# Will this change to a Trainium2 kernel pass its check?

The kernel runs 3 model parts in a row (glmedge, zamba, falcon3) on the 8 cores of one Trainium2 chip. It is written with Tile and Bass and kept as a source tree under src/, which a build step joins into one file. The check builds it, runs it in the instruction-level simulator with the race detector on, and compares the outputs with a reference. The source before the change passes.

## The change

~~~diff
--- a/src/common/residual.py
+++ b/src/common/residual.py
@@ -9,13 +9,15 @@
 def partial_sums(k):
     k.partials += 1
     return k.arena.tile(PARTIAL, [P, CORES, OWN + 2], BF16, "partial", k.partials)
-def add_parts(k, parts):
-    add, count = k.nc.vector.tensor_tensor, CORES
-    while count > 2:
-        count //= 2
-        add(parts[:, :count, :OWN], parts[:, :count, :OWN], parts[:, count : 2 * count, :OWN], ALU.add)
+def add_parts(k, parts, on_pe=True):
+    if on_pe:
+        bank = k.arena.single("parts")
+        for r in range(CORES):
+            k.nc.tensor.matmul(bank[:, :OWN], k.consts.ident[:], parts[:, r, :OWN], start=r == 0, stop=r == CORES - 1)
+        return bank[:, :OWN]
     total = k.arena.tile(TOTAL, [P, OWN], F32, "total")
-    add(total[:], parts[:, 0, :OWN], parts[:, 1, :OWN], ALU.add)
+    for r in range(1, CORES):
+        k.nc.gpsimd.tensor_tensor(total[:], total[:] if r > 1 else parts[:, 0, :OWN], parts[:, r, :OWN], ALU.add)
     return total[:]
 def send_turned(k, i, x, gain):
     nc = k.nc
--- a/src/falcon3/chain.py
+++ b/src/falcon3/chain.py
@@ -5,7 +5,7 @@
 from src.falcon3.qkv import operand, project
 from src.falcon3.rope import rotate, to_dimensions
 from src.falcon3.scores import attend
-def decode(k, f, x3, after):
+def decode(k, f, x3):
     rows, squares = pick_rows(k, f, x3)
     yield 1500
     send_rows(k, f, rows, squares)
@@ -27,8 +27,6 @@
     mixed = mix(k, f, probs_t, p_new, v_new)
     yield 1000
     k.stream.need("falcon3 out")
-    while not after():
-        yield 200
     project_out(k, f, mixed)
     yield k.exchange.left("falcon3") + 2500
     finish(k, f, x3)
--- a/src/glmedge/finish.py
+++ b/src/glmedge/finish.py
@@ -1,13 +1,14 @@
 from src.common.residual import X2, add_parts, send_turned
 from src.common.types import ALU, BF16, OWN, P, TILES
 def finish(k, g, i):
-    yield k.exchange.left(("a", i)) + (1000, 1000, 3000)[i]
-    total = add_parts(k, k.exchange.a[i][:])
+    yield k.exchange.left(("a", i)) + (2000, 1000, 8000)[i]
+    total = add_parts(k, k.exchange.a[i][:], on_pe=i != 1)
+    yield 4500 if i == 1 else 0
     if i == 0:
         g.all_x2 = k.arena.tile(X2, [P, TILES, OWN], BF16, "x2")
     x2 = g.x2[i] = g.all_x2[:, i, :]
     k.nc.vector.tensor_tensor(x2, total, g.x1[i][:], ALU.add)
-    yield 4000
+    yield (1500, 5500, 2500)[i]
     send_turned(k, i, x2, k.vectors.own("g_a_zamba"))
     if i == TILES - 1:
         yield k.exchange.left(("b", i)) + 3000
--- a/src/schedule.py
+++ b/src/schedule.py
@@ -50,7 +50,6 @@
     loom.weave(mlp.gate_up(k, g, 0, (0, 1)), second)
     z.load_weights()
     loom.until(lambda: last.done and second.done, second, last)
-    z.load_states()
     z.make_constants()
     f.make_constants()
     sides, keys_0 = [], Side(keys.turn_keys(k, f, 0), 8000)
@@ -76,13 +75,15 @@
             sides.append(factor)
         if i < 2:
             loom.weave(mlp.gate_up(k, g, i + 1, (1,)), keys_0, *sides)
+        if i == 0:
+            z.load_states()
     return sides
 def finished(k, g, z, i):
     end = glmedge_finish.finish(k, g, i)
     while i not in g.x2:
         yield next(end)
     after = next(end, 0)
-    yield k.exchange.left(("b", i)) + (1000, 4000, 4000)[i]
+    yield k.exchange.left(("b", i)) + (1000, 2500, 5000)[i]
     yield from inproj.factors(k, z, i)
     if after:
         yield 1000
@@ -96,10 +97,11 @@
         while 0 not in z.x3:
             yield next(end)
         ends.append(Side(end, 8000))
+        yield 1000
         while not turned.done:
             yield 500
         falcon3_rope.spread_zero(k, f)
-        yield from falcon3_chain.decode(k, f, z.x3[0], lambda: z.sent == 3)
+        yield from falcon3_chain.decode(k, f, z.x3[0])
     for i in range(3):
         rest = sides + ends
         if i:
--- a/src/zamba/finish.py
+++ b/src/zamba/finish.py
@@ -8,6 +8,7 @@
     yield k.exchange.left(("a", i)) + (0, 2000, 500)[i]
     factor = z.end_factor(i)
     rstd_of_parts(k, factor[:], sums(k.exchange.a[i][:]), ALL_CHANNELS, EPS)
+    yield 1500
     total = add_parts(k, k.exchange.a[i][:])
     if i == 0:
         z.all_x3 = k.arena.tile(X3, [P, TILES, OWN], BF16, "x3")
~~~

## Review

The change moves add_parts onto the tensor engine or gpsimd, drops the wait on z.sent in decode, and moves load_states later. First question: where does src/ name add_parts, arena.single, load_states, TOTAL and sent?

~~~text
$ grep -rnE 'add_parts|single\(|load_states|TOTAL|\.sent\b|"parts"|partial_sums' src
src/schedule.py:53:    z.load_states()
src/schedule.py:102:        yield from falcon3_chain.decode(k, f, z.x3[0], lambda: z.sent == 3)
src/common/arena.py:59:    def single(self, name, dtype=F32):
src/common/vectors.py:37:        bank = k.arena.single("vectors_t", BF16)[:].rearrange("p (n f) -> p n f", n=8)
src/common/vectors.py:41:        bank = k.arena.single("spread")
src/common/residual.py:8:PARTIAL, TOTAL = Place("partial", 0, 4128, 2), Place("temp_a", 8192)
src/common/residual.py:9:def partial_sums(k):
src/common/residual.py:12:def add_parts(k, parts):
src/common/residual.py:17:    total = k.arena.tile(TOTAL, [P, OWN], F32, "total")
src/common/residual.py:25:    bank = k.arena.single("turned", BF16)[:].rearrange("p (n f) -> p n f", n=8)
src/zamba/mix.py:9:    bank = k.arena.single("val", BF16)
src/zamba/link.py:6:    bank = k.arena.single("cross")[:].rearrange("p (j f) -> p j f", j=4)
src/zamba/inproj.py:17:    bank = k.arena.single("factor_row")
src/zamba/decay.py:26:    sums = k.arena.single("sums")
src/zamba/plan.py:22:        self.sent = 0
src/zamba/plan.py:66:    def load_states(self):
src/zamba/conv.py:5:    bank = k.arena.single("conv")
src/zamba/finish.py:3:from src.common.residual import X3, add_parts
src/zamba/finish.py:11:    total = add_parts(k, k.exchange.a[i][:])
src/zamba/out.py:3:from src.common.residual import partial_sums
src/zamba/out.py:10:    bank = k.arena.single("mix_t", BF16)[:].rearrange("p (n f) -> p n f", n=8)
src/zamba/out.py:14:    partial = z.partial = partial_sums(k)
src/zamba/out.py:26:    z.sent = i + 1
src/glmedge/prologue.py:12:        bank = k.arena.single("x_t", BF16)[:].rearrange("p (n f) -> p n f", n=8)
src/glmedge/mlp.py:3:from src.common.residual import partial_sums
src/glmedge/mlp.py:44:        bank = k.arena.single("hid_t", BF16)[:].rearrange("p (n f) -> p n f", n=8)
src/glmedge/mlp.py:51:    partial = partial_sums(k)
src/glmedge/rope.py:24:    bank = k.arena.single("qk_t", BF16)[:].rearrange("p (n f) -> p n f", n=8)
src/glmedge/finish.py:1:from src.common.residual import X2, add_parts, send_turned
src/glmedge/finish.py:5:    total = add_parts(k, k.exchange.a[i][:])
src/glmedge/attention.py:25:    bank = k.arena.single("probs_t", BF16)[:].rearrange("p (n f) -> p n f", n=8)
src/glmedge/attention.py:30:    mix = k.arena.single("mix")
src/falcon3/mix.py:8:    bank = k.arena.single("fprobs_t", BF16)[:].rearrange("p (n f) -> p n f", n=8)
src/falcon3/mix.py:19:    spread = k.arena.single("p_new")
src/falcon3/mix.py:26:    out = k.arena.single("fmix")[:, : 2 * ROWS].rearrange("p (n r) -> p n r", n=2)
src/falcon3/handover.py:8:    bank = k.arena.single("rows_t", BF16)[:].rearrange("p (n f) -> p n f", n=8)
src/falcon3/handover.py:17:    total = k.arena.single("fsums")
src/falcon3/rope.py:24:    bank = k.arena.single("fqk_t", BF16)[:].rearrange("p (n f) -> p n f", n=8)
src/falcon3/finish.py:6:    bank = k.arena.single("fsum")
src/falcon3/scores.py:8:    new, bank = k.arena.single("new_scores"), k.arena.single("fscores")
(43 lines in all)
~~~

The grep lists the users of add_parts (glmedge/finish.py, zamba/finish.py) and single at arena.py 59. Next question: how does arena.py place tiles and PSUM banks?

~~~text
$ cat -n src/common/arena.py | sed -n '1,80p'
1	from typing import NamedTuple
2	from src.common.types import F32, P
3	REGIONS = {
4	    "gate_up": 49152,
5	    "down": 24576,
6	    "qkv": 16384,
7	    "wo": 8192,
8	    "zin": 37120,
9	    "ring_a": 3 * 4128,
10	    "ring_b": 3 * 4128,
11	    "small_x": 1024,
12	    "const": 4288,
13	    "resid": 6784,
14	    "partial": 2 * 4128,
15	    "temp_a": 9216,
16	    "temp_b": 23072,
17	}
18	BANK = 2048
19	class Place(NamedTuple):
20	    region: str
21	    offset: int
22	    size: int = 0
23	    copies: int = 1
24	    def at(self, i):
25	        return START[self.region] + self.offset + (i % self.copies) * self.size
26	def starts():
27	    at, out = 0, {}
28	    for name, size in REGIONS.items():
29	        assert size % 32 == 0, name
30	        out[name] = at
31	        at += size
32	    return out
33	START = starts()
34	class Arena:
35	    MAIN, SIDE, SINGLE = (0, 2), (4,), (6, 7)
36	    def __init__(self, tc, stack):
37	        self.sbuf = stack.enter_context(tc.sbuf_pool(name="arena", bufs=1))
38	        self.psum = stack.enter_context(tc.psum_pool(name="banks", bufs=1))
39	        self.turn = {self.MAIN: 0, self.SIDE: 0, self.SINGLE: 0}
40	    def tile(self, place, shape, dtype, name, i=0):
41	        width = 4 if dtype == F32 else 2
42	        for n in shape[1:]:
43	            width *= n
44	        end = place.offset + (place.size * place.copies if place.size else width)
45	        assert end <= REGIONS[place.region] and (not place.size or width <= place.size), (name, end, width)
46	        return self.sbuf.tile(list(shape), dtype, name=f"{name}_{i}", offset=place.at(i))
47	    def _banks(self, name, slots, size, dtype):
48	        self.turn[slots] += 1
49	        at = slots[(self.turn[slots] - 1) % len(slots)] * BANK
50	        return self.psum.tile([P, size // (4 if dtype == F32 else 2)], dtype, name=name, offset=at)
51	    def pair(self, name):
52	        self.turn[self.MAIN] += 1
53	        at = self.MAIN[(self.turn[self.MAIN] - 1) % len(self.MAIN)]
54	        return [self.psum.tile([P, 512], F32, name=f"{name}_{n}", offset=(at + n) * BANK) for n in range(2)]
55	    def main(self, n, name):
56	        return self.psum.tile([P, 512], F32, name=name, offset=n * BANK)
57	    def wide(self, name):
58	        return self._banks(name, self.SIDE, 2 * BANK, F32)
59	    def single(self, name, dtype=F32):
60	        return self._banks(name, self.SINGLE, BANK, dtype)
~~~

The earlier grep showed schedule.py calling load_states at line 53 and decode at line 102, without the surrounding order. Question here: in which order does schedule.py weave the chains before and after the lines that the change moves?

~~~text
$ cat -n src/schedule.py | sed -n '1,80p'
1	from concourse import mybir
2	from src.common.weave import Side, drain
3	from src.falcon3 import chain as falcon3_chain, keys, rope as falcon3_rope
4	from src.falcon3.plan import Falcon3
5	from src.glmedge import attention, finish as glmedge_finish, mlp, prologue, qkv, wo
6	from src.glmedge.plan import Glmedge
7	from src.zamba import chain, finish as zamba_finish, inproj, out
8	from src.zamba.plan import Zamba
9	ENGINES = {getattr(mybir.EngineType, name) for name in ("PE", "Activation", "DVE", "Pool", "SP")}
10	def loads(k, g, z, f):
11	    g.load_first()
12	    g.load_rest()
13	    for layer in (g, z, f):
14	        layer.load_vectors()
15	def attention_part(k, g):
16	    loom, due = k.loom, k.exchange.due
17	    loom.weave(prologue.first_norm(k, g, 0))
18	    attend = []
19	    for i in range(3):
20	        norm = Side(prologue.first_norm(k, g, i + 1) if i < 2 else iter(()))
21	        loom.weave(qkv.project(k, g, i), norm, *attend)
22	        drain(norm)
23	        if i == 0:
24	            g.load_own()
25	            k.vectors.load()
26	        attend.append(Side(attention.attend(k, g, i)))
27	    loom.until(lambda: attend[1].done, *attend[:2])
28	    loom.reach(due["a", 0])
29	    k.vectors.turn()
30	    k.stream.release(4)
31	    loom.weave(wo.attention_out(k, g, 0))
32	    norm = Side(wo.second_norm(k, g, 0))
33	    loom.until(lambda: norm.done, norm, attend[2])
34	    k.stream.release(4)
35	    loom.reach(due["a", 1], attend[2])
36	    loom.weave(wo.attention_out(k, g, 1), attend[2])
37	    norm = Side(wo.second_norm(k, g, 1))
38	    loom.until(lambda: norm.done and attend[2].done, norm, attend[2])
39	    def last_tile():
40	        yield from wo.attention_out(k, g, 2, side=True)
41	        yield from wo.second_norm(k, g, 2)
42	    return Side(last_tile())
43	def mlp_part(k, g, z, f, last):
44	    loom = k.loom
45	    first, second = Side(mlp.factor(k, g, 0)), Side(mlp.factor(k, g, 1))
46	    loom.until(lambda: first.done, first)
47	    k.stream.need("gate and up")
48	    k.stream.release(4)
49	    loom.stream.wait = 0
50	    loom.weave(mlp.gate_up(k, g, 0, (0, 1)), second)
51	    z.load_weights()
52	    loom.until(lambda: last.done and second.done, second, last)
53	    z.load_states()
54	    z.make_constants()
55	    f.make_constants()
56	    sides, keys_0 = [], Side(keys.turn_keys(k, f, 0), 8000)
57	    for i in range(3):
58	        turned = Side(mlp.turn_hidden(k, g, i), 3000)
59	        if i < 2:
60	            loom.until(lambda: i + 1 in g.factor_m, *sides)
61	            loom.weave(mlp.gate_up(k, g, i + 1, (0,)), turned, keys_0, *sides)
62	        else:
63	            drain(keys_0)
64	            z.start()
65	            loom.until(lambda: 0 in z.row, *sides)
66	            k.stream.need("values")
67	            loom.weave(inproj.project_steps_and_states(k, z, 0), turned, *sides)
68	            loom.weave(inproj.project_values(k, z, 0, (0, 1)), turned, *sides)
69	        loom.until(lambda: turned.done, turned, *sides)
70	        k.stream.need("down")
71	        k.stream.rate = 190.0
72	        loom.weave(mlp.down(k, g, i), keys_0, *sides)
73	        sides.append(Side(finished(k, g, z, i)))
74	        if i == 0:
75	            factor = Side(mlp.factor(k, g, 2))
76	            sides.append(factor)
77	        if i < 2:
78	            loom.weave(mlp.gate_up(k, g, i + 1, (1,)), keys_0, *sides)
79	    return sides
80	def finished(k, g, z, i):
~~~

The lines so far showed that single alternates banks 6 and 7 (arena.py 35, 59) and that TOTAL lies at temp_a 8192. Question: how do lines 80 onward of schedule.py order finished, the ends and decode?

~~~text
$ cat -n src/schedule.py | sed -n '80,150p'
80	def finished(k, g, z, i):
81	    end = glmedge_finish.finish(k, g, i)
82	    while i not in g.x2:
83	        yield next(end)
84	    after = next(end, 0)
85	    yield k.exchange.left(("b", i)) + (1000, 4000, 4000)[i]
86	    yield from inproj.factors(k, z, i)
87	    if after:
88	        yield 1000
89	        yield from end
90	def zamba_part(k, g, z, f, sides):
91	    loom = k.loom
92	    turned = Side(keys.turn_keys(k, f, 1))
93	    ends, before = [turned], None
94	    def first_output():
95	        end = zamba_finish.finish(k, z, 0, g.x2[0])
96	        while 0 not in z.x3:
97	            yield next(end)
98	        ends.append(Side(end, 8000))
99	        while not turned.done:
100	            yield 500
101	        falcon3_rope.spread_zero(k, f)
102	        yield from falcon3_chain.decode(k, f, z.x3[0], lambda: z.sent == 3)
103	    for i in range(3):
104	        rest = sides + ends
105	        if i:
106	            loom.until(lambda: i in z.row, *rest)
107	            loom.weave(inproj.project_steps_and_states(k, z, i), before, *rest)
108	        first = Side(chain.decays_and_links(k, z, i))
109	        if i:
110	            loom.weave(inproj.project_values(k, z, i, (0, 1)), before, first, *rest)
111	            loom.until(lambda: before.done, before, first, *rest)
112	            k.stream.need("out")
113	            loom.weave(out.project_out(k, z, i - 1), first, *rest)
114	            if i == 2:
115	                k.root.store()
116	            ends.append(Side(first_output() if i == 1 else zamba_finish.finish(k, z, i - 1, g.x2[i - 1])))
117	            rest = sides + ends
118	        loom.weave(inproj.project_values(k, z, i, (2, 3)), first, *rest)
119	        before = Side(chain.values_and_mix(k, z, i))
120	        k.stream.need("gate")
121	        loom.weave(inproj.project_gate(k, z, i), first, before, *rest)
122	        loom.until(lambda: first.done, first, before, *rest)
123	    loom.until(lambda: before.done, before, *ends)
124	    loom.weave(out.project_out(k, z, 2), *ends)
125	    k.root.store()
126	    ends.append(Side(zamba_finish.finish(k, z, 2, g.x2[2])))
127	    loom.until(lambda: all(side.done for side in sides + ends), *sides, *ends)
128	def run(k):
129	    g, z, f = Glmedge(k), Zamba(k), Falcon3(k)
130	    with k.tc.manual_schedule(engines=ENGINES):
131	        loads(k, g, z, f)
132	        sides = mlp_part(k, g, z, f, attention_part(k, g))
133	        f.load_weights()
134	        k.stream.rate = 240.0
135	        zamba_part(k, g, z, f, sides)
136	        k.exchange.close()
~~~

schedule.py 80-136 showed finished and first_output stepping their generators until x2 or x3 is set, and decode waiting for sent before. Question: which memory do the exchange's a and b occupy, and where are its waits defined?

~~~text
$ cat -n src/common/exchange.py | sed -n '1,80p'
1	from src.common.arena import Place
2	from src.common.types import BF16, CORES, F32, OWN, P, TILES, U16
3	ROW = OWN + 2
4	RING_A, RING_B = Place("ring_a", 0, 4128, 3), Place("ring_b", 0, 4128, 3)
5	SMALL = Place("small_x", 0)
6	GROUP = [list(range(CORES))]
7	LANES = 44
8	OPEN = 2
9	LATENCY = 9000
10	def sums(view):
11	    return view[..., OWN:ROW].bitcast(F32)
12	def words(view):
13	    return view.bitcast(U16)
14	class Exchange:
15	    def __init__(self, tc, arena, stack, loom):
16	        nc = tc.nc
17	        self.nc, self.used, self.loom, self.due, self.open = nc, 0, loom, {}, []
18	        self.a = [arena.tile(RING_A, [P, CORES, ROW], BF16, "ring_a", i) for i in range(TILES)]
19	        self.b = [arena.tile(RING_B, [P, CORES, ROW], BF16, "ring_b", i) for i in range(TILES)]
20	        self.small = arena.tile(SMALL, [P, CORES, 64], BF16, "small_x")
21	        self.staged = [nc.dram_tensor(f"staged_{i}", [P, CORES, tiles, OWN], BF16) for i, tiles in enumerate((TILES, TILES - 1))]
22	        self.staged_last = nc.dram_tensor("staged_last", [16, CORES, 2 * OWN], BF16)
23	        into = [t[:] for t in (*self.a, *self.b, self.small, *self.staged, self.staged_last)]
24	        self.cc = stack.enter_context(tc.collective(replica_groups=GROUP, shared_outs=into, sems=LANES))
25	    def lane(self):
26	        self.used += 1
27	        return self.cc.sems[self.used - 1]
28	    def left(self, key):
29	        return max(0, self.due[key] - self.loom.clock)
30	    def _send(self, key, dst, src, **how):
31	        self.due[key] = self.loom.clock + LATENCY
32	        lane, own = self.lane(), self.lane()
33	        inc = self.cc.remote_dma_broadcast_einops(words(dst), words(src), remote_sem=lane, local_sem=own, **how)
34	        self.cc.wait_inc(lane, inc, acquire=[dst])
35	        self.open.append((own, src))
36	        self.close(OPEN)
37	    def close(self, count=0):
38	        while len(self.open) > count:
39	            own, src = self.open.pop(0)
40	            inc = self.nc.gpsimd.remote_dma_broadcast_local_sem_inc
41	            self.cc.wait_inc(own, inc, acquire_for_writing=[src], block_collective=True)
42	    def gather(self, key, dst, src):
43	        self._send(key, dst, src, repeat="R p f -> S p R f")
44	    def scatter(self, key, dst, src):
45	        self._send(key, dst, src, rearrange="R p S f -> S p R f")
46	    def operand(self, i, n):
47	        return self.b[i][:, n // 2, n % 2 * P : n % 2 * P + P]
~~~

exchange.py showed rings a and b with three slots of 4128 bytes and each send followed by wait_inc with acquire on its destination. Hazards so far: TOTAL and banks 6 and 7. Question: which Place objects in src lie in temp_a, and at which offsets?

~~~text
$ grep -rnE 'Place\("' src
src/common/consts.py:4:AT = {name: Place("const", 256 * i) for i, name in enumerate(("ident", "upto", "after", "ones", "hide"))}
src/common/consts.py:5:EPSILONS = Place("const", 256 * len(AT))
src/common/vectors.py:4:RAW, TURNED, ROW, SPREAD = Place("const", 1344), Place("const", 1600), Place("const", 1728), Place("const", 2304)
src/common/vectors.py:5:PAIRS_RAW, PAIRS = Place("const", 4160), Place("const", 4192)
src/common/exchange.py:4:RING_A, RING_B = Place("ring_a", 0, 4128, 3), Place("ring_b", 0, 4128, 3)
src/common/exchange.py:5:SMALL = Place("small_x", 0)
src/common/residual.py:6:X1, ROUNDED, X2, X3 = Place("resid", 0, 1024, TILES), Place("resid", 3072, 512, TILES), Place("resid", 3072), Place("resid", 0)
src/common/residual.py:7:SENT, JUNK = Place("resid", 4608, 544, TILES), Place("resid", 6240)
src/common/residual.py:8:PARTIAL, TOTAL = Place("partial", 0, 4128, 2), Place("temp_a", 8192)
src/zamba/plan.py:6:WZ, WVAL, WBC, WDT, WO = Place("zin", 0), Place("zin", 16384), Place("zin", 32768), Place("zin", 36864), Place("qkv", 0)
src/zamba/plan.py:7:SKIP, FACTORS = Place("const", 3936), Place("const", 4064, 32, TILES)
src/zamba/plan.py:8:U, INTER, TAPS_D, SKIP_D = (Place("temp_b", at) for at in (0, 3872, 14592, 19712))
src/zamba/plan.py:9:VAL_T, GATED = Place("temp_b", 4896), Place("temp_b", 4896)
src/zamba/plan.py:10:PUT, GET = Place("temp_b", 5920, 256, TILES), Place("temp_b", 6688)
src/zamba/plan.py:11:VAL_DT, MIX_T, DECAYED = Place("temp_b", 6944), Place("temp_b", 6944), Place("temp_b", 7968, 1024, 2)
src/zamba/plan.py:12:STEPS, FADE, CROSS = Place("temp_b", 10016), Place("temp_b", 10016), Place("temp_b", 12064)
src/zamba/plan.py:13:FACTOR_ROW, DIAGONAL, DECAYS = Place("temp_b", 12832, 512, 2), Place("temp_b", 13856), Place("temp_b", 14368)
src/zamba/plan.py:14:SILU_Z, SMALL, STATS = Place("temp_b", 20736, 1024, 2), Place("temp_b", 22784, 32, 5), Place("temp_b", 14464, 32, 4)
src/glmedge/plan.py:6:WQ, WK, WV = Place("qkv", 0), Place("qkv", 8192), Place("qkv", 12288)
src/glmedge/plan.py:7:WO, GATE, UP, DOWN = Place("wo", 0), Place("gate_up", 0), Place("gate_up", 24576), Place("down", 0)
src/glmedge/plan.py:8:X, X_OWN = Place("down", 0, 4096, TILES), Place("zin", 32768)
src/glmedge/plan.py:9:COS, SIN, GAIN, GAIN_RAW = (Place("const", at) for at in (3456, 3648, 3840, 3904))
src/glmedge/plan.py:10:STATS, FACTORS = Place("temp_b", 14080, 32, 16), Place("const", 4064, 32, TILES)
src/glmedge/plan.py:11:QK, TURNED_QK, BY_COS, BY_SIN = (Place("temp_b", at) for at in (0, 1536, 2304, 3072))
src/glmedge/plan.py:12:V, K_T, Q_T = Place("temp_b", 3840, 256, TILES), Place("temp_b", 4608), Place("temp_b", 5376, 512, 2)
src/glmedge/plan.py:13:PROBS, PROBS_T, MIXED = Place("temp_b", 6400, 1536, 2), Place("temp_b", 9472, 1536, 2), Place("temp_b", 12544, 512, TILES)
src/glmedge/plan.py:14:SILU, HID, HID_T = Place("temp_a", 0, 768, 2), Place("temp_a", 1536, 768, 4), Place("temp_a", 4608, 1536, 2)
src/falcon3/plan.py:5:WQ, WK, WV, WO = Place("gate_up", 0), Place("gate_up", 16384), Place("gate_up", 24576), Place("gate_up", 32768)
src/falcon3/plan.py:6:VALUES, KEYS_T = Place("down", 0), (Place("wo", 0), Place("down", 16384))
src/falcon3/plan.py:7:SEL, SEL_X, BY_ROW = Place("const", 3968), Place("const", 4000), Place("const", 4224)
src/falcon3/plan.py:8:KEYS = Place("temp_b", 0, 2048, 4), Place("temp_a", 0, 2048, 4)
src/falcon3/plan.py:9:BY_COS, BY_SIN, TURNED, V_NEW, PART = (Place("temp_a", at) for at in (0, 1024, 2048, 2560, 0))
src/falcon3/plan.py:10:Q_SPREAD, SCORES, PROBS = Place("temp_a", 4096), Place("temp_a", 4096), Place("temp_a", 5152)
src/falcon3/plan.py:11:X_T, OUT = Place("temp_a", 6144), Place("temp_a", 6144)
src/falcon3/plan.py:13:    Place("temp_a", at) for at in (7168, 7296, 7360, 7424, 7488, 7616, 7680, 7712, 5696)
src/falcon3/plan.py:15:ROWS_T, SENT = Place("temp_a", 7840), Place("temp_a", 3072)
~~~

The Falcon3 project_out is released from its wait on z.sent by the change, and its body has not been shown. The lines did not show where Falcon3 sends under the key falcon3. Question: what order does chain.py give, and what does project_out follow?

~~~text
$ cat -n src/falcon3/chain.py | sed -n '1,50p'
1	from src.falcon3.finish import finish, store
2	from src.falcon3.handover import pick_rows, send_rows
3	from src.falcon3.mix import mix, spread_new, turn_probs
4	from src.falcon3.out import project_out
5	from src.falcon3.qkv import operand, project
6	from src.falcon3.rope import rotate, to_dimensions
7	from src.falcon3.scores import attend
8	def decode(k, f, x3, after):
9	    rows, squares = pick_rows(k, f, x3)
10	    yield 1500
11	    send_rows(k, f, rows, squares)
12	    yield k.exchange.left("rows")
13	    operand(k, f)
14	    yield 2000
15	    k.stream.need("falcon3 qkv")
16	    turned, v_new = rotate(k, f, project(k, f))
17	    yield 2500
18	    q_t, k_new = to_dimensions(k, f, turned)
19	    yield 1500
20	    probs = attend(k, f, q_t, k_new)
21	    yield 3500
22	    probs_t, diagonal = turn_probs(k, f, probs)
23	    yield 1200
24	    p_new = spread_new(k, f, diagonal)
25	    yield 700
26	    k.stream.need("falcon3 values")
27	    mixed = mix(k, f, probs_t, p_new, v_new)
28	    yield 1000
29	    k.stream.need("falcon3 out")
30	    while not after():
31	        yield 200
32	    project_out(k, f, mixed)
33	    yield k.exchange.left("falcon3") + 2500
34	    finish(k, f, x3)
35	    yield 9000
36	    store(k)
~~~

falcon3/out.py is imported at chain.py 4. Question: which tiles does its project_out use?

~~~text
$ cat -n src/falcon3/out.py | sed -n '1,40p'
1	from src.common.types import BF16, CORES, OWN
2	from src.falcon3.config import BATCH, HEADS
3	from src.falcon3.plan import PART
4	GROUP, BLOCK = 32, 512
5	def project_out(k, f, mix_t):
6	    nc = k.nc
7	    bank = k.arena.single("fwo")
8	    for n in range(2 * HEADS):
9	        head, half = n // 2, n % 2
10	        for group in range(4):
11	            x = mix_t[:, half, head * BATCH : head * BATCH + BATCH]
12	            w = f.wo[n, group * BLOCK : group * BLOCK + BLOCK]
13	            out = bank[GROUP * group : GROUP * group + BATCH, :]
14	            nc.tensor.matmul(out, x, w, start=n == 0, stop=n == 2 * HEADS - 1, tile_position=(0, GROUP * group))
15	    part = f.tile(PART, [BATCH, CORES, OWN], BF16, "fpart")
16	    for group in range(4):
17	        copy = nc.vector.tensor_copy if group % 2 else nc.scalar.copy
18	        rows = bank[GROUP * group : GROUP * group + BATCH, :].rearrange("p (s c) -> p s c", s=2)
19	        copy(part[:, 2 * group : 2 * group + 2, :], rows)
20	    k.exchange.scatter("falcon3", k.exchange.a[0][:BATCH, :, :OWN], part[:])
~~~

out.py 20 scatters into a[0]. Open: bank 6 or 7 across the yield 0 in glmedge/finish.py. Question: what does weave.py do with a yield of 0?

~~~text
$ cat -n src/common/weave.py | sed -n '1,80p'
1	COLUMNS_PER_NS = 1.5
2	class Side:
3	    def __init__(self, steps, wait=0):
4	        self.steps, self.wait, self.done = steps, wait, False
5	    def pass_time(self, ns):
6	        self.wait -= ns
7	        while not self.done and self.wait <= 0:
8	            wait = next(self.steps, None)
9	            self.done, self.wait = wait is None, wait or 0
10	    def drain(self):
11	        for _ in self.steps:
12	            pass
13	        self.done = True
14	def drain(*sides):
15	    for side in sides:
16	        side.drain()
17	class Loom:
18	    def __init__(self):
19	        self.clock, self.stream = 0, None
20	    def _pass_time(self, ns, sides):
21	        self.clock += ns
22	        for side in sides:
23	            side.pass_time(ns)
24	    def weave(self, main, *sides):
25	        for columns in main:
26	            ns = columns / COLUMNS_PER_NS
27	            self._pass_time(ns, sides)
28	            self.stream.pass_time(ns)
29	    def until(self, ready, *sides):
30	        while not ready():
31	            self._pass_time(250, sides)
32	    def reach(self, time, *sides):
33	        self.until(lambda: self.clock >= time, *sides)
~~~

weave.py 7-9 runs on at once after a yield of 0, so nothing enters between sum and use there. New hazard: PART [BATCH, CORES, OWN] at temp_a 0 may cover Falcon3's SENT at 3072, whose rows send is closed two sends later (exchange.py 36-41). Question: how large is SENT in handover.py, and does its send read it?

~~~text
$ cat -n src/falcon3/handover.py | sed -n '1,40p'
1	from src.common.transposes import turn
2	from src.common.types import ALU, BF16, CORES, F32, P
3	from src.falcon3.config import BATCH, FIRST, STEP
4	from src.falcon3.plan import ROWS_T, SENT, SQUARES
5	ROWS = 2 * BATCH
6	def pick_rows(k, f, x3):
7	    nc = k.nc
8	    bank = k.arena.single("rows_t", BF16)[:].rearrange("p (n f) -> p n f", n=8)
9	    turn(nc, k.consts, bank, [x3[:, j::2] for j in range(2)])
10	    picked = bank[:, :2, FIRST : FIRST + STEP * ROWS : STEP]
11	    rows, squares = f.tile(ROWS_T, [P, 2, ROWS], BF16, "rows_t_sb"), f.tile(SQUARES, [P, 2, ROWS], BF16, "fsquares")
12	    nc.vector.tensor_copy(rows[:], picked)
13	    nc.vector.tensor_tensor(squares[:], rows[:], rows[:], ALU.mult)
14	    return rows, squares
15	def send_rows(k, f, rows, squares):
16	    nc = k.nc
17	    total = k.arena.single("fsums")
18	    for n in range(2):
19	        nc.tensor.matmul(total[:, :ROWS], k.consts.ones[:], squares[:, n, :], start=n == 0, stop=n == 1)
20	    sent = f.tile(SENT, [P, CORES, 64], BF16, "fsent")
21	    gain = k.vectors.own("g_a_falcon").unsqueeze(1).unsqueeze(3).to_broadcast([P, 4, 2, BATCH])
22	    for half in range(2):
23	        mine = rows[:, :, half * BATCH : half * BATCH + BATCH].unsqueeze(1).to_broadcast([P, 4, 2, BATCH])
24	        nc.vector.tensor_tensor(sent[:, half::2, :ROWS].rearrange("p s (n b) -> p s n b", n=2), mine, gain, ALU.mult)
25	        sums = total[:, half * BATCH : half * BATCH + BATCH].unsqueeze(1).to_broadcast([P, 4, BATCH])
26	        nc.vector.tensor_copy(sent[:, half::2, ROWS:].bitcast(F32), sums)
27	    k.exchange.scatter("rows", k.exchange.small[:], sent[:])
~~~

SENT [P, CORES, 64] BF16 fills 1024 bytes from temp_a 3072, so it lies under PART from 0. Question: how many columns do the Zamba projections yield per tile, which sets how many sends come between rows and PART?

~~~text
$ cat -n src/zamba/inproj.py | sed -n '1,75p'
1	from src.common.exchange import sums
2	from src.common.norms import rstd_of_parts
3	from src.common.tables import SILU
4	from src.common.types import ACT, ALU, BF16, F32, KT, P, WIDTH
5	from src.zamba.config import CHANNELS, EPS, HEADS, TAPS
6	from src.zamba.plan import DIAGONAL, FACTOR_ROW, SILU_Z, TILES_U
7	EACH = 4
8	def factors(k, z, i):
9	    nc = k.nc
10	    factor = z.factor[i] = z.stat(i)
11	    rstd_of_parts(k, factor[:], sums(k.exchange.b[i][:]), WIDTH, EPS)
12	    yield 2500
13	    diagonal = k.arena.tile(DIAGONAL, [P, 2, P], BF16, "diagonal", i)
14	    nc.vector.tensor_scalar_mul(diagonal[:, 0, :], k.consts.ident[:], factor[:])
15	    nc.vector.scalar_tensor_tensor(diagonal[:, 1, :], k.consts.ident[:], factor[:], diagonal[:, 0, :], ALU.mult, ALU.subtract)
16	    yield 1500
17	    bank = k.arena.single("factor_row")
18	    for part in range(2):
19	        nc.tensor.matmul(bank[:, :P], k.consts.ones[:], diagonal[:, part, :], start=part == 0, stop=part == 1)
20	    z.row[i] = k.arena.tile(FACTOR_ROW, [P, P], F32, "factor_row", i)
21	    nc.scalar.copy(z.row[i][:], bank[:, :P])
22	def to_tokens(k, z, i, row, tiles):
23	    count = tiles.stop - tiles.start
24	    raw = z.u_bank[i][tiles.start // (TILES_U - 1)][:, : count * P].rearrange("p (m f) -> p m f", m=count)
25	    out = z.u[:, tiles, TAPS - 1 + i * P : TAPS - 1 + i * P + P]
26	    k.nc.vector.tensor_tensor(out, raw, row[:].unsqueeze(1).to_broadcast([P, count, P]), ALU.mult)
27	def project_steps_and_states(k, z, i):
28	    nc = k.nc
29	    z.u_bank[i] = [k.arena.main(n, f"u{n}") for n in range(2)]
30	    bank = z.u_bank[i][1]
31	    z.steps[i] = bank[:, P : P + HEADS]
32	    for n in range(KT):
33	        k.stream.mark = nc.tensor.matmul(z.steps[i], k.exchange.operand(i, n), z.wdt[:, n, :], start=n == 0, stop=n == KT - 1).ins.name
34	        yield 50
35	    for n in range(KT):
36	        k.stream.mark = nc.tensor.matmul(bank[:, :P], z.wbc[:, n, :], k.exchange.operand(i, n), start=n == 0, stop=n == KT - 1).ins.name
37	        yield P
38	    to_tokens(k, z, i, z.row[i], slice(TILES_U - 1, TILES_U))
39	def project_values(k, z, i, tiles):
40	    bank = z.u_bank[i][0]
41	    for m in tiles:
42	        for n in range(KT):
43	            w = z.wval[n, m * P : m * P + P]
44	            to = bank[:, m * P : m * P + P]
45	            k.stream.mark = k.nc.tensor.matmul(to, w, k.exchange.operand(i, n), start=n == 0, stop=n == KT - 1).ins.name
46	            yield P
47	    if m == TILES_U - 2:
48	        to_tokens(k, z, i, z.row[i], slice(0, TILES_U - 1))
49	def project_gate(k, z, i):
50	    bank, factor, pipe = k.arena.main(2, "z"), z.factor[i], k.pipe
51	    silu_z = k.arena.tile(SILU_Z, [P, CHANNELS], BF16, "silu_z", i)
52	    def evacuate():
53	        pipe.act(lambda: k.nc.scalar.activation(silu_z[:], bank[:, :CHANNELS], ACT.Silu, scale=factor[:]))
54	        return {(pipe.by_act, 1): [silu_z, bank, factor]}
55	    for first in range(0, KT, EACH):
56	        products = [(bank[:, :CHANNELS], k.exchange.operand(i, n), z.wz[n], n == 0, n == KT - 1) for n in range(first, first + EACH)]
57	        used, last = [k.exchange.b[i], *z.wz.tiles_of(first, first + EACH)], first + EACH == KT
58	        if last:
59	            k.tables.use(SILU)
60	        pipe.piece(products, used if last else [*used, bank], evacuate if last else None)
61	        yield CHANNELS * EACH
62	    z.silu_z[i] = silu_z
~~~

The result gave the columns per projection: rows is likely sent before Zamba tile 1, and PART written before or near tile 2. The count of sends between decides whether SENT is closed. Question: how long do the sides values_and_mix and decays_and_links last in zamba/chain.py, ahead of the last project_out?

~~~text
$ cat -n src/zamba/chain.py | sed -n '1,32p'
1	from src.zamba.conv import convolve_states, convolve_values
2	from src.zamba.decay import begin_steps, fades, step_sizes
3	from src.zamba.link import links
4	from src.zamba.mix import mix, values_by_token
5	from src.zamba.out import turn_gated
6	def decays_and_links(k, z, i):
7	    while i and i - 1 not in z.gated:
8	        yield 300
9	    begin_steps(k, z, i)
10	    yield 2500
11	    steps = step_sizes(k, z, i)
12	    yield 2500
13	    fades(k, z, i, steps)
14	    yield 1000
15	    convolve_states(k, z, i)
16	    yield 2500
17	    links(k, z, i)
18	def values_and_mix(k, z, i):
19	    yield 1200
20	    convolve_values(k, z, i)
21	    yield 1500
22	    with_dt = values_by_token(k, z, i)
23	    while i not in z.silu_z or i not in z.cross:
24	        yield 300
25	    yield 1500
26	    mix(k, z, i, with_dt)
27	    yield 2000
28	    turn_gated(k, z, i)
~~~

chain.py gave the side lengths; PART likely comes before Zamba tile 2 is sent, with one send after rows, so SENT is still open. Still open: whether that late close makes a cycle or only an unordered write; the exact clock of PART is an estimate too. Question: does the check stop on the reuse of SENT by PART, and under which name?

## Verdict

1. The change sums on PE or gpsimd, moves load_states later, retunes yields and removes the wait for z.sent == 3 before Falcon3's project_out.
2. Sums: a yield of 0 runs on at once (weave.py 7-9), so nothing takes bank 6 or 7 between sum and use. Among the places printed, none but TOTAL starts at or above temp_a 8192.
3. SENT fills temp_a 3072 to 4096 (8 x 64 x 2 bytes); PART fills 0 to 4096 (8 x 256 x 2). The close of the rows send comes after two later sends (exchange.py 36-41). The removed wait put Zamba's last send before PART.
4. By the loom's clock, rows likely precedes Zamba's send 1, and PART likely precedes send 2 by one or two gate-sized steps. One send lies between, so SENT is open.
5. The close naming SENT then follows Falcon3's scatter, which reads PART, while PART's slot likely waits for SENT's last use: a cycle. If Tile drops that use, it is a data race instead; this stays open and weighs less.

Forecast: deadlock.

## The check

~~~text
tile_stack_glmedge_zamba_falcon3.py: 48 modules, 1603 lines
E   concourse.bass_interp.DeadlockException: Deadlock detected!
E   Tile fpart_0_3767 (needed by I-3768, InstTensorCopy from src/falcon3/out.py:19) is waiting for a slot of tag 'offset=180544 bytes=4096 bufs=1 align_bytes=32' of pool 'arena' (bufs=1); live tiles on the bytes of that tag's free slots: fsent_0_2804.
E   If tiles on the same bytes must be live at the same time, give one of them other bytes, for example with offset= or a larger ring window.
Core 0 deadlocked waiting for tile slot fpart_0_3767 (space=SB, bytes=524288, tag=Some("offset=180544 bytes=4096 bufs=1 align_bytes=32_arena_95")) in I-3768
(cores stuck: [0]; every core's waits and its program are in check.log)
1 failed
~~~

## Finding the cause

The build stopped on fpart waiting for the bytes of fsent, as step 5 named; 180544 is the placement of PART. A cure is to move SENT off those bytes while keeping decode unblocked. Question: which files use SENT, TOTAL, OUT, X_T and PART, and with which shapes, so that temp_a from 8192 on can be judged?

~~~text
$ grep -rnE '\b(SENT|TOTAL|OUT|X_T|PART|ROWS_T)\b|"temp_a"' src
src/common/arena.py:15:    "temp_a": 9216,
src/common/residual.py:7:SENT, JUNK = Place("resid", 4608, 544, TILES), Place("resid", 6240)
src/common/residual.py:8:PARTIAL, TOTAL = Place("partial", 0, 4128, 2), Place("temp_a", 8192)
src/common/residual.py:18:    total = k.arena.tile(TOTAL, [P, OWN], F32, "total")
src/common/residual.py:24:    sent = k.arena.tile(SENT, [P, OWN + 2], BF16, "sent", i)
src/glmedge/plan.py:14:SILU, HID, HID_T = Place("temp_a", 0, 768, 2), Place("temp_a", 1536, 768, 4), Place("temp_a", 4608, 1536, 2)
src/falcon3/handover.py:4:from src.falcon3.plan import ROWS_T, SENT, SQUARES
src/falcon3/handover.py:11:    rows, squares = f.tile(ROWS_T, [P, 2, ROWS], BF16, "rows_t_sb"), f.tile(SQUARES, [P, 2, ROWS], BF16, "fsquares")
src/falcon3/handover.py:20:    sent = f.tile(SENT, [P, CORES, 64], BF16, "fsent")
src/falcon3/plan.py:8:KEYS = Place("temp_b", 0, 2048, 4), Place("temp_a", 0, 2048, 4)
src/falcon3/plan.py:9:BY_COS, BY_SIN, TURNED, V_NEW, PART = (Place("temp_a", at) for at in (0, 1024, 2048, 2560, 0))
src/falcon3/plan.py:10:Q_SPREAD, SCORES, PROBS = Place("temp_a", 4096), Place("temp_a", 4096), Place("temp_a", 5152)
src/falcon3/plan.py:11:X_T, OUT = Place("temp_a", 6144), Place("temp_a", 6144)
src/falcon3/plan.py:13:    Place("temp_a", at) for at in (7168, 7296, 7360, 7424, 7488, 7616, 7680, 7712, 5696)
src/falcon3/plan.py:15:ROWS_T, SENT = Place("temp_a", 7840), Place("temp_a", 3072)
src/falcon3/finish.py:3:from src.falcon3.plan import OUT
src/falcon3/finish.py:12:    y = f.tile(OUT, [BATCH, 2 * OWN], BF16, "fout")
src/falcon3/qkv.py:4:from src.falcon3.plan import FACTOR, X_T
src/falcon3/qkv.py:12:    x_t = f.x_t = f.tile(X_T, [P, KT, GROUP], BF16, "fx_t")
src/falcon3/out.py:3:from src.falcon3.plan import PART
src/falcon3/out.py:15:    part = f.tile(PART, [BATCH, CORES, OWN], BF16, "fpart")
~~~

The scheduler's output named one slot. Question: does check.log list other instructions or tiles waiting at the stop, beside fpart and fsent?

~~~text
$ grep -rnE 'waiting for|live tiles|fsent|fpart' check.log
7:Core 0, ins I-3769, InstTensorCopy from src/falcon3/out.py:19 deadlocked waiting for instruction I-3768, InstTensorCopy from src/falcon3/out.py:19 to complete in instruction I-3769
8:Core 0, ins I-3770, InstTensorCopy from src/falcon3/out.py:19 deadlocked waiting for instruction I-3769, InstTensorCopy from src/falcon3/out.py:19 to complete in instruction I-3770
9:Core 0, ins I-3770, InstTensorCopy from src/falcon3/out.py:19 deadlocked waiting for instruction I-3768, InstTensorCopy from src/falcon3/out.py:19 to start in instruction I-3770
10:Core 0, ins I-3771, InstTensorCopy from src/falcon3/out.py:19 deadlocked waiting for instruction I-3768, InstTensorCopy from src/falcon3/out.py:19 to complete in instruction I-3771
11:Core 0, ins I-3771, InstTensorCopy from src/falcon3/out.py:19 deadlocked waiting for instruction I-3770, InstTensorCopy from src/falcon3/out.py:19 to complete in instruction I-3771
12:Core 0, ins I-3771, InstTensorCopy from src/falcon3/out.py:19 deadlocked waiting for instruction I-3769, InstTensorCopy from src/falcon3/out.py:19 to start in instruction I-3771
13:Core 0, ins I-3772, InstRemoteDMABroadcastHostgenTriggerAnt from src/common/exchange.py:33 deadlocked waiting for instruction I-3770, InstTensorCopy from src/falcon3/out.py:19 to complete in instruction I-3772
14:Core 0, ins I-3772, InstRemoteDMABroadcastHostgenTriggerAnt from src/common/exchange.py:33 deadlocked waiting for instruction I-3771, InstTensorCopy from src/falcon3/out.py:19 to complete in instruction I-3772
15:Core 0, ins I-3772, InstRemoteDMABroadcastHostgenTriggerAnt from src/common/exchange.py:33 deadlocked waiting for instruction I-3768, InstTensorCopy from src/falcon3/out.py:19 to complete in instruction I-3772
16:Core 0, ins I-3772, InstRemoteDMABroadcastHostgenTriggerAnt from src/common/exchange.py:33 deadlocked waiting for instruction I-3769, InstTensorCopy from src/falcon3/out.py:19 to complete in instruction I-3772
17:Core 0, ins I-3773, InstRemoteWaitInc from src/common/exchange.py:34 deadlocked waiting for instruction I-3772, InstRemoteDMABroadcastHostgenTriggerAnt from src/common/exchange.py:33 to complete in instruction I-3773
18:Core 0, ins I-3774, InstRemoteWaitInc from src/common/exchange.py:41 deadlocked waiting for instruction I-3773, InstRemoteWaitInc from src/common/exchange.py:34 to start in instruction I-3774
19:Core 0, ins I-3777, BassTileCriticalSection from src/common/pipeline.py:8 deadlocked waiting for instruction I-3771, InstTensorCopy from src/falcon3/out.py:19 to start in instruction I-3777
20:Core 0, ins I-3784, InstRemoteWaitInc from src/common/pipeline.py:8 deadlocked waiting for instruction I-3777, BassTileCriticalSection from src/common/pipeline.py:8 to start in instruction I-3784
21:Core 0, ins I-3785, InstRemoteWaitInc from src/common/pipeline.py:8 deadlocked waiting for instruction I-3784, InstRemoteWaitInc from src/common/pipeline.py:8 to start in instruction I-3785
[cut]
~~~

The grep of the places gave the shape of y in Falcon3's finish, [BATCH, 2 * OWN] in BF16, but not the lines around it. Question: which tile does falcon3/finish.py place at OUT, and does it end below temp_a 8192?

~~~text
$ cat -n src/falcon3/finish.py | sed -n '1,22p'
1	from src.common.types import BF16, CORES, OWN
2	from src.falcon3.config import BATCH
3	from src.falcon3.plan import OUT
4	def finish(k, f, x3):
5	    nc, parts = k.nc, k.exchange.a[0]
6	    bank = k.arena.single("fsum")
7	    for half in range(2):
8	        out = bank[:BATCH, half * OWN : half * OWN + OWN]
9	        nc.tensor.matmul(out, f.sel_x[:, half, :], x3, start=True, stop=False)
10	        for r in range(half, CORES, 2):
11	            nc.tensor.matmul(out, k.consts.ident[:BATCH, :BATCH], parts[:BATCH, r, :OWN], start=False, stop=r >= CORES - 2)
12	    y = f.tile(OUT, [BATCH, 2 * OWN], BF16, "fout")
13	    nc.scalar.copy(y[:], bank[:BATCH, :])
14	    staged = k.exchange.staged_last
15	    k.root.send(staged[:], lambda r: staged[:, r, :], y[:])
16	def store(k):
17	    staged = k.exchange.staged_last[:].rearrange("b r (h c) -> b h r c", h=2)
18	    rows = lambda half: k.outs[2][half * BATCH : half * BATCH + BATCH, :].rearrange("b (r c) -> b r c", c=OWN)
19	    k.root.store(*((rows(half), staged[:, half]) for half in range(2)))
~~~

The size of X_T was not shown by the earlier lines. Question: which shapes does falcon3/qkv.py give its operand and the other tiles placed in temp_a?

~~~text
$ cat -n src/falcon3/qkv.py | sed -n '1,30p'
1	from src.common.norms import rstd
2	from src.common.types import ALU, AXIS, BF16, F32, KT, P, WIDTH
3	from src.falcon3.config import BATCH, EPS, HEAD
4	from src.falcon3.plan import FACTOR, X_T
5	GROUP = 32
6	def operand(k, f):
7	    nc, small = k.nc, k.exchange.small
8	    factor = f.tile(FACTOR, [P, BATCH], F32, "ffactor")
9	    sums = small[:, :, 2 * BATCH :].bitcast(F32)
10	    nc.vector.tensor_reduce(factor[:].unsqueeze(2), sums.rearrange("p r b -> p b r"), AXIS.X, ALU.add)
11	    rstd(k, factor[:], factor[:], WIDTH, EPS)
12	    x_t = f.x_t = f.tile(X_T, [P, KT, GROUP], BF16, "fx_t")
13	    nc.vector.memset(x_t[:, :, BATCH:], 0.0)
14	    data = small[:, :, : 2 * BATCH].rearrange("p r (n b) -> p r n b", n=2)
15	    spread = factor[:].unsqueeze(1).unsqueeze(1).to_broadcast([P, KT // 2, 2, BATCH])
16	    nc.vector.tensor_tensor(x_t[:, :, :BATCH].rearrange("p (r n) b -> p r n b", n=2), data, spread, ALU.mult)
17	def project(k, f):
18	    nc, x_t = k.nc, f.x_t
19	    bank = k.arena.single("fqkv")
20	    for n in range(KT):
21	        for group in range(4):
22	            w = (f.wq[n, slice(0, HEAD)], f.wq[n, slice(HEAD, None)], f.wk[n], f.wv[n])[group]
23	            out = bank[GROUP * group : GROUP * group + GROUP, :HEAD]
24	            nc.tensor.matmul(out, x_t[:, n, :], w, start=n == 0, stop=n == KT - 1, tile_position=(0, GROUP * group))
25	    return bank[:, :HEAD]
~~~

The lines showed X_T ending at 7168 (6144 + 16 x 32 x 2), fout ending below 8192, and TOTAL as the one Place in temp_a from 8192 on; check.log traces the stuck copies to out.py 19. Question: does the kernel build and pass with SENT at 8192?

The message names fpart, placed at PART (temp_a 0, 4096 bytes), waiting for the bytes of the live tile fsent at SENT (temp_a 3072, 1024 bytes). The use that keeps fsent live is likely the close of the rows send, the wait_inc with acquire_for_writing at exchange.py 41. That close comes after two later sends. Between rows and the copies at out.py 19 there is likely one, Zamba's send for tile 1, so the closing wait stands behind Falcon3's own scatter, which reads fpart: check.log lines 13 to 18 show copies, scatter, marker and closing wait in that chain. The change set this off by deleting "while not after()" in falcon3/chain.py, which had put Zamba's last send, and so the close, before project_out.

~~~diff
--- a/src/falcon3/plan.py
+++ b/src/falcon3/plan.py
@@ -12,7 +12,7 @@
 Q_T, K_NEW, DIAGONAL, P_NEW, MIX_T, FACTOR, STATS, SQUARES, PROBS_T = (
     Place("temp_a", at) for at in (7168, 7296, 7360, 7424, 7488, 7616, 7680, 7712, 5696)
 )
-ROWS_T, SENT = Place("temp_a", 7840), Place("temp_a", 3072)
+ROWS_T, SENT = Place("temp_a", 7840), Place("temp_a", 8192)
 class Falcon3:
     def __init__(self, k):
         self.k, self.w, self.keys = k, k.of(NAME), {}
~~~

The build should get past fpart, since SENT at 8192 to 9216 shares bytes with TOTAL, whose use for GLM tile 1 likely ends well before rows is sent. The check then likely passes, with Falcon3's output still free of the wait for Zamba's last send.

~~~text
tile_stack_glmedge_zamba_falcon3.py: 48 modules, 1603 lines
Relative error of output 0 in the simulator: 4.297e-03
Relative error of output 1 in the simulator: 6.472e-03
Relative error of output 2 in the simulator: 7.220e-03
1 passed
~~~

## Why

The change deleted "while not after()" in falcon3/chain.py, so Falcon3's project_out no longer waited for z.sent == 3. PART (fpart, temp_a 0 to 4096) covers SENT (fsent, 3072 to 4096), the source of the rows send, whose closing wait at exchange.py 41 is issued after two later exchange sends. The build message names fpart waiting for bytes on which fsent is live; check.log shows Falcon3's scatter waiting for the copies at out.py 19, and a closing wait behind that scatter's marker. Moving only SENT to 8192 passed, which bears out the shared bytes; that this closing wait is the one for rows was inferred, and no run restored the deleted wait alone. In these runs, PART over SENT's bytes deadlocked without the wait for Zamba's last send, while that wait, or separate bytes without it, held.

Read before the verdict: src/common/arena.py:1-80, src/schedule.py:1-80, src/schedule.py:80-150, src/common/exchange.py:1-80, src/falcon3/chain.py:1-50, src/falcon3/out.py:1-40, src/common/weave.py:1-80, src/falcon3/handover.py:1-40, src/zamba/inproj.py:1-75, src/zamba/chain.py:1-32.
